# Will this change to a Trainium2 kernel pass its check?

The kernel runs 4 model parts in a row (deberta, vae, musicgen, opt350) on the 8 cores of one Trainium2 chip. It is written with Tile and Bass and kept as a source tree under src/, which a build step joins into one file. The check builds it, runs it in the instruction-level simulator with the race detector on, and compares the outputs with a reference. The source before the change passes.

## The change

~~~diff
--- a/src/common/consts.py
+++ b/src/common/consts.py
@@ -1,6 +1,7 @@
 import numpy as np
 from src.common.arena import BF, F32
 MASKED = -1.0e30
+EPS = 1e-5
 def tables():
     p = np.arange(128)
     eye = np.eye(128)
@@ -22,8 +23,9 @@
         self.eye32 = arena.place("eye32", [128, 128], F32, offset)
         self.eye = arena.place("eye", [128, 128], BF, offset + 512)
         self.ones = arena.place("ones", [128, 128], BF, offset + 768)
-        self.all32 = arena.place("tables32", [128, total], F32, offset + 1280)
-        low = -(-(offset + 1280 + 4 * total) // 32) * 32
+        self.eps = arena.place("eps", [128, 1], F32, offset + 1024)
+        self.all32 = arena.place("tables32", [128, total], F32, offset + 1056)
+        low = -(-(offset + 1056 + 4 * total) // 32) * 32
         self.all = arena.place("tables", [128, total], BF, low)
         self.eye_data = nc.inline_tensor(all_tables["eye"].astype(np.float32), name="eye_table")
         self.rest_data = nc.inline_tensor(np.concatenate([all_tables[k] for k in self.rest], 1).astype(np.float32), name="rest_table")
@@ -35,6 +37,7 @@
     def load_eye(self, stream):
         nc = self.nc
         nc.vector.memset(self.ones[:], 1.0)
+        nc.vector.memset(self.eps[:], EPS)
         stream.load(self.eye32, (self.eye32[:], self.eye_data[:, :]))
         nc.vector.tensor_copy(self.eye[:], self.eye32[:])
     def load_rest(self, stream):
--- a/src/common/norm.py
+++ b/src/common/norm.py
@@ -1,34 +1,38 @@
 from concourse import mybir
 ALU, ACT = mybir.AluOpType, mybir.ActivationFunctionType
-def normalize(k, s, z, zb, c, sq, stat, banks, eps, ready, parts, idle=None):
+def round_and_square(k, s, z, zb, sq, written):
+    s.pool.after(s.dve, written)
+    s.act.after(s.dve, written)
+    rounded = s.pool.up(k.nc.gpsimd.tensor_copy(zb, z))
+    return (s.pool, rounded), (s.act, s.act.up(k.nc.scalar.activation(sq, z, ACT.Square)))
+def normalize(k, s, z, zb, c, sq, stat, banks, ready, parts, idle=None):
     nc, (_, blocks, n) = k.nc, z.shape
     pe, act, dve = s.pe, s.act, s.dve
-    mean, var = (k.arena.bank(b)[:, 0:n] for b in banks)
+    total, squares = (k.arena.bank(b)[:, 0:n] for b in banks)
+    mean, var = stat[:, 0, :], stat[:, 1, :]
     spread = lambda ap, m: ap.unsqueeze(1).to_broadcast([128, m, n])
-    for b in range(blocks):
-        if b == 0 or ready[b] != ready[b - 1]:
-            pe.after(*ready[b])
-        mm = nc.tensor.matmul(mean, k.consts.ones[:], zb[:, b, :], start=b == 0, stop=b == blocks - 1)
-    dve.after(pe, pe.up(mm))
+    for i, (ps, source) in enumerate(((total, zb), (squares, sq))):
+        for b in range(blocks):
+            if b == 0 or ready[b] != ready[b - 1]:
+                pe.after(*ready[b][i])
+            mm = nc.tensor.matmul(ps, k.consts.ones[:], source[:, b, :], start=b == 0, stop=b == blocks - 1)
+        pe.up(mm)
     if idle:
-        idle(0)
-    for i, (b0, b1) in enumerate(parts):
-        out = nc.vector.scalar_tensor_tensor(c[:, b0:b1, :], spread(mean, b1 - b0), -1.0 / (blocks * 128), z[:, b0:b1, :], ALU.mult, ALU.add)
-        dve.up(out)
-        if i == 0:
-            act.after(dve)
-            pe.after(act, act.up(nc.scalar.activation(sq[:, b0:b1, :], c[:, b0:b1, :], ACT.Square)))
-        else:
-            dve.after(dve)
-            pe.after(dve, dve.up(nc.vector.tensor_tensor(sq[:, b0:b1, :], c[:, b0:b1, :], c[:, b0:b1, :], ALU.mult)))
-        for b in range(b0, b1):
-            mm = nc.tensor.matmul(var, k.consts.ones[:], sq[:, b, :], start=b == 0, stop=b == blocks - 1)
-    dve.after(pe, pe.up(mm))
-    if idle:
-        idle(1)
-    act.after(dve, dve.up(nc.vector.tensor_scalar(stat, var, 1.0 / (blocks * 128), eps, ALU.mult, ALU.add)))
-    act.up(nc.scalar.activation(stat, stat, ACT.Ln))
+        idle()
+    scale = 1.0 / (blocks * 128)
+    dve.after(pe, pe.n - 1)
+    dve.up(nc.vector.tensor_scalar(mean, total, scale, None, ALU.mult))
+    dve.after(dve)
+    dve.up(nc.vector.tensor_tensor(var, mean, mean, ALU.mult))
+    dve.after(pe)
+    dve.after(dve)
+    act.after(dve, dve.up(nc.vector.scalar_tensor_tensor(var, squares, scale, var, ALU.mult, ALU.subtract)))
+    act.up(nc.scalar.activation(var, var, ACT.Ln, bias=k.consts.eps[:]))
     act.after(act)
-    dve.after(act, act.up(nc.scalar.activation(stat, stat, ACT.Exp, scale=-0.5)))
-    return [dve.up(nc.vector.tensor_tensor(c[:, b0:b1, :], c[:, b0:b1, :], spread(stat, b1 - b0), ALU.mult)) for b0, b1 in parts]
+    root = act.up(nc.scalar.activation(var, var, ACT.Exp, scale=-0.5))
+    for b0, b1 in parts:
+        dve.up(nc.vector.tensor_tensor(c[:, b0:b1, :], z[:, b0:b1, :], spread(mean, b1 - b0), ALU.subtract))
+    dve.after(act, root)
+    dve.after(dve)
+    return [dve.up(nc.vector.tensor_tensor(c[:, b0:b1, :], c[:, b0:b1, :], spread(var, b1 - b0), ALU.mult)) for b0, b1 in parts]
 
--- a/src/deberta/config.py
+++ b/src/deberta/config.py
@@ -6,7 +6,6 @@
 HALF = 80
 QUERIES = 640
 WINDOW = TOKENS + 1024
-EPS = 1e-5
 VECTORS = ("b_o", "g_a", "b_a", "b_down", "g_m", "b_m", "b_up")
 SPEC = {
     "deberta_w_q": (None, ("core_a", "core_b")),
--- a/src/deberta/ffn.py
+++ b/src/deberta/ffn.py
@@ -1,15 +1,14 @@
 from concourse import mybir
 from src.common import tables
-from src.common.norm import normalize
+from src.common.norm import normalize, round_and_square
 from src.common.warm import keep_warm
-from src.deberta.config import EPS, HALF, HB, KB, MINE
+from src.deberta.config import HALF, HB, KB, MINE
 ALU, ACT = mybir.AluOpType, mybir.ActivationFunctionType
 PARTS = ((0, 3), (3, 6))
 def residual(k, s, m, bias, x, d):
     s.dve.after(s.pe)
     out = k.nc.vector.scalar_tensor_tensor(d.z[:, m, :], k.arena.bank(m)[:, 0:MINE], k.dp.col(bias, m), x[:, m, :], ALU.add, ALU.add)
-    s.act.after(s.dve, s.dve.up(out))
-    return s.act, s.act.up(k.nc.scalar.copy(d.zb[:, m, :], d.z[:, m, :]))
+    return round_and_square(k, s, d.z[:, m, :], d.zb[:, m, :], d.sq[:, m, :], s.dve.up(out))
 def scaled(k, s, d, out, gain, bias, finished):
     for engine, (b0, b1), n in zip((s.act, s.dve), PARTS, finished):
         engine.after(s.dve, n)
@@ -34,7 +33,7 @@
                 mm = nc.tensor.matmul(k.arena.bank(m)[:, 0:MINE], d.w_oB[:, j, 128 * m:128 * m + 128], slots[:, j, 160:320], start=False, stop=j == 1)
             pe.up(mm)
             ready.append(residual(k, s, m, "b_o", d.xoT, d))
-        finished = normalize(k, s, d.z, d.zb, d.work, d.sq, d.stat[:], (6, 7), EPS, ready, PARTS, lambda i: keep_warm(k, 5, (4, 20)[i]))
+        finished = normalize(k, s, d.z, d.zb, d.work, d.sq, d.stat, (6, 7), ready, PARTS, lambda: keep_warm(k, 5, 20))
         scaled(k, s, d, d.x1b, "g_a", "b_a", finished)
         s.act.last(d.x1b)
         s.dve.last(d.x1b)
@@ -42,8 +41,9 @@
         for b in range(KB):
             dve.up(nc.vector.tensor_scalar(d.x1[:, b, :], d.work[:, b, :], k.dp.col("g_a", b), k.dp.col("b_a", b), ALU.mult, ALU.add))
         s.pe.last(d.gotA, d.gotB, d.w_oA, d.w_oB, d.zb, d.sq, k.arena.psum, k.consts.ones, k.consts.eye)
-        s.act.last(d.z, d.zb, d.work, d.sq, d.stat, k.dp.cols)
-        s.dve.last(d.gotB, d.xoT, d.z, d.work, d.sq, d.stat, d.x1, k.arena.psum, k.dp.cols)
+        s.pool.last(d.z, d.zb)
+        s.act.last(d.z, d.work, d.sq, d.stat, k.dp.cols, k.consts.eps)
+        s.dve.last(d.gotB, d.xoT, d.z, d.work, d.stat, d.x1, k.arena.psum, k.dp.cols)
 def expand(k, d):
     nc = k.nc
     with k.sections.open("d_up") as s:
@@ -69,11 +69,12 @@
                 mm = nc.tensor.matmul(k.arena.bank(m)[:, 0:MINE], d.w_down[a // 6][:, a % 6, 128 * m:128 * m + 128], d.hid[:, a, :], start=a == 0, stop=a == HB - 1)
             s.pe.up(mm)
             ready.append(residual(k, s, m, "b_down", d.x1, d))
-        finished = normalize(k, s, d.z, d.zb, d.work, d.sq, d.stat[:], (6, 7), EPS, ready, PARTS, lambda i: keep_warm(k, 5, (4, 20)[i]))
+        finished = normalize(k, s, d.z, d.zb, d.work, d.sq, d.stat, (6, 7), ready, PARTS, lambda: keep_warm(k, 5, 20))
         scaled(k, s, d, d.y0T, "g_m", "b_m", finished)
         s.pe.last(*d.w_down, d.hid, d.zb, d.sq, k.arena.psum, k.consts.ones, k.consts.eye)
-        s.act.last(d.z, d.zb, d.work, d.sq, d.stat, d.y0T, k.dp.cols)
-        s.dve.last(d.z, d.work, d.sq, d.stat, d.x1, d.y0T, k.arena.psum, k.dp.cols)
+        s.pool.last(d.z, d.zb)
+        s.act.last(d.z, d.work, d.sq, d.stat, d.y0T, k.dp.cols, k.consts.eps)
+        s.dve.last(d.z, d.work, d.stat, d.x1, d.y0T, k.arena.psum, k.dp.cols)
 def turn_back(k, d):
     nc = k.nc
     with k.sections.open("d_turn_back") as s:
--- a/src/deberta/plan.py
+++ b/src/deberta/plan.py
@@ -48,7 +48,7 @@
         self.sq = at("d_sq", [128, KB, MINE], BF, o + 10_240)
         self.zb = at("d_zb", [128, KB, MINE], BF, o + 12_160)
         self.hid = at("d_hid", [128, HB, MINE], BF, o)
-        self.stat = at("d_stat", [128, MINE], F32, o + 7_680)
+        self.stat = at("d_stat", [128, 2, MINE], F32, DEBERTA_TOKENS + 11_520)
         self.y0T = at("d_y0T", [128, KB, MINE], BF, o + 8_320)
         self.y0 = at("d_y0", [HALF, 2, KB * 128], BF, o)
         self.home = at("d_home", [HALF, 8, 2, KB * 128], BF, VAE_WORK)
--- a/src/opt350/config.py
+++ b/src/opt350/config.py
@@ -1,6 +1,5 @@
 B, DIM, HID, PAST = 24, 1024, 512, 128
 KB, HB = DIM // 128, HID // 128
-EPS = 1e-5
 SCALE = 0.125
 VECTORS = ("b_q", "b_k", "b_v", "b_o", "g_a", "b_a", "b_up", "b_down", "g_m", "b_m")
 CORES = ("core_a", "core_b", "hbm")
--- a/src/opt350/plan.py
+++ b/src/opt350/plan.py
@@ -37,7 +37,7 @@
         self.sq = at("o_sq", [128, KB, B], BF, o + 2_304)
         self.zb = at("o_zb", [128, KB, B], BF, OPT_WORK + 2_400)
         self.x1b = at("o_x1b", [128, KB, B], BF, o + 2_688)
-        self.stat = at("o_stat", [128, B], F32, o + 3_072)
-        self.hid = at("o_hid", [128, HB, B], BF, o + 3_168)
+        self.stat = at("o_stat", [128, 2, B], F32, o + 3_072)
+        self.hid = at("o_hid", [128, HB, B], BF, o + 3_264)
         self.y = at("o_y", [B, DIM], BF, OPT_WORK)
 
--- a/src/opt350/tail.py
+++ b/src/opt350/tail.py
@@ -1,9 +1,8 @@
 from concourse import mybir
 from src.common.gemm import accumulate, fold_senders
-from src.common.norm import normalize
-from src.common.warm import keep_warm
+from src.common.norm import normalize, round_and_square
 from src.opt350 import attention
-from src.opt350.config import B, EPS, HB, KB
+from src.opt350.config import B, HB, KB
 ALU, ACT = mybir.AluOpType, mybir.ActivationFunctionType
 def block(a):
     return slice(128 * a, 128 * a + 128)
@@ -17,14 +16,12 @@
     return columns.unsqueeze(2).to_broadcast([128, KB, B])
 def whole(k, s, o, n, bias, gain):
     nc, dve = k.nc, s.dve
-    keep_warm(k, 7, 14)
     ps = k.arena.bank(1)[:, 0:KB * B]
     dve.after(s.pe, fold_senders(k, s, ps, o.got[n]))
-    total = lambda out: nc.vector.tensor_tensor(out[:], ps.rearrange("p (a t) -> p a t", t=B), wide(k.op.span(bias, KB)), ALU.add)
-    step = dve, dve.up(total(o.zb))
-    dve.up(total(o.z))
+    whole_sum = nc.vector.tensor_tensor(o.z[:], ps.rearrange("p (a t) -> p a t", t=B), wide(k.op.span(bias, KB)), ALU.add)
+    steps = round_and_square(k, s, o.z[:], o.zb[:], o.sq[:], dve.up(whole_sum))
     dve.after(dve)
-    normalize(k, s, o.z, o.zb, o.work, o.sq, o.stat[:], (2, 3), EPS, [step] * KB, ((0, KB),), lambda i: keep_warm(k, 7, (4, 8)[i]))
+    normalize(k, s, o.z, o.zb, o.work, o.sq, o.stat, (2, 3), [steps] * KB, ((0, KB),))
     dve.after(dve)
     dve.up(nc.vector.tensor_tensor(o.work[:], o.work[:], wide(k.op.span(gain, KB)), ALU.mult))
     dve.after(dve)
@@ -51,8 +48,9 @@
         dve.after(dve)
         parts(k, s, o, 1, lambda a: [(o.w["down"][:, b, block(a)], o.hid[:, b, :]) for b in range(HB)], o.x1)
         s.pe.last(o.w["up"], o.w["down"], o.x1b, o.hid, o.got[0], o.zb, o.sq, k.consts.eye, k.consts.ones, k.arena.psum)
-        s.act.last(o.work, o.sq, o.stat, o.hid, k.op.cols, k.arena.psum)
-        s.dve.last(o.z, o.zb, o.work, o.stat, o.x1, o.x1b, o.part[1], k.op.cols, k.arena.psum)
+        s.pool.last(o.z, o.zb)
+        s.act.last(o.z, o.sq, o.stat, o.hid, k.op.cols, k.consts.eps, k.arena.psum)
+        s.dve.last(o.z, o.work, o.stat, o.x1, o.x1b, o.part[1], k.op.cols, k.arena.psum)
 def result(k, o):
     nc = k.nc
     with k.sections.open("o_result") as s:
@@ -67,7 +65,8 @@
             copy = nc.scalar.copy if half == 0 else nc.vector.tensor_copy
             e.up(copy(o.y[:, 512 * half:512 * half + 512], ps))
         s.pe.last(o.x1b, o.got[1], o.zb, o.sq, k.consts.eye, k.consts.ones, k.arena.psum)
-        s.act.last(o.work, o.sq, o.stat, o.y, k.arena.psum)
-        s.dve.last(o.z, o.zb, o.work, o.stat, o.x1b, o.y, k.op.cols, k.arena.psum)
+        s.pool.last(o.z, o.zb)
+        s.act.last(o.z, o.sq, o.stat, o.y, k.consts.eps, k.arena.psum)
+        s.dve.last(o.z, o.work, o.stat, o.x1b, o.y, k.op.cols, k.arena.psum)
     nc.sync.dma_start(out=k.outs[3][:, :], in_=o.y[:])
 
~~~

## Review

The diff moves d_stat to DEBERTA_TOKENS + 11_520, doubles it to two rows, and widens o_stat while pushing o_hid up by 96 bytes. This look asks where DEBERTA_TOKENS, OPT_WORK and the constants region are defined, and which tiles are placed against those names.

~~~text
$ grep -rnE 'DEBERTA_TOKENS|OPT_WORK|Consts\(|CONSTS|VAE_WORK' src
src/opt350/plan.py:2:from src.common.map import OPT_DOWN, OPT_TURNED, OPT_WEIGHTS, OPT_WORK
src/opt350/plan.py:14:        o = OPT_WORK
src/opt350/plan.py:38:        self.zb = at("o_zb", [128, KB, B], BF, OPT_WORK + 2_400)
src/opt350/plan.py:42:        self.y = at("o_y", [B, DIM], BF, OPT_WORK)
src/deberta/plan.py:2:from src.common.map import DEBERTA_DOWN, DEBERTA_TOKENS, DEBERTA_UP, VAE_WORK
src/deberta/plan.py:9:        o = DEBERTA_TOKENS
src/deberta/plan.py:42:        o = DEBERTA_TOKENS
src/deberta/plan.py:54:        self.home = at("d_home", [HALF, 8, 2, KB * 128], BF, VAE_WORK)
src/vae/plan.py:2:from src.common.map import EDGES, HOME_1, VAE_WEIGHTS, VAE_WORK
src/vae/plan.py:19:        o = VAE_WORK
src/schedule.py:31:        self.consts = Consts(self.nc, self.arena, 0)
src/common/map.py:5:OPT_WORK = 33_408
src/common/map.py:10:VAE_WORK = DEBERTA_DOWN
src/common/map.py:11:DEBERTA_TOKENS = DEBERTA_DOWN + 36_864
src/common/map.py:12:OPT_DOWN = DEBERTA_TOKENS
src/common/map.py:13:OPT_TURNED = DEBERTA_TOKENS + 8_192
src/common/map.py:14:HOME_1 = DEBERTA_TOKENS + 18_432
src/common/map.py:15:DEBERTA_HEADS = DEBERTA_TOKENS + 30_720
~~~

Definitions of the map names sit in src/common/map.py lines 5 to 15; d_stat lands in the region from DEBERTA_TOKENS, where OPT_DOWN also starts, and src/deberta/plan.py line 42 sets o to the same base. Following that, which DeBERTa tiles lie at o + 11_520 to o + 12_800, given that d_stat now spans 1,280 bytes there?

~~~text
$ cat -n src/deberta/plan.py | sed -n '1,60p'
1	from src.common.arena import BF, F32
2	from src.common.map import DEBERTA_DOWN, DEBERTA_TOKENS, DEBERTA_UP, VAE_WORK
3	from src.deberta.config import HALF, HB, KB, MINE, QUERIES, TOKENS, WINDOW
4	class Plan:
5	    def __init__(self, arena):
6	        at = arena.place
7	        self.w_up = [at(f"d_w_up{i}", [128, KB, 768], BF, DEBERTA_UP + 9_216 * i) for i in range(4)]
8	        self.w_down = [at(f"d_w_down{i}", [128, 6, KB * 128], BF, DEBERTA_DOWN + 9_216 * i) for i in range(4)]
9	        o = DEBERTA_TOKENS
10	        self.xT = at("d_xT", [128, KB, TOKENS], BF, o)
11	        self.x = [at(f"d_x{i}", [128, KB * 128], BF, o + 15_360 + 1_536 * i) for i in range(10)]
12	        self.s = [at(f"d_s{i}", [128, TOKENS], F32, o + 15_360 + 5_120 * i) for i in range(2)]
13	        self.p = [at(f"d_p{i}", [128, TOKENS], BF, o + 25_600 + 2_560 * i) for i in range(2)]
14	        o += 30_720
15	        self.w_qkv = [at(f"d_w_{n}", [128, KB, 192], BF, o + 2_304 * i) for i, n in enumerate("qkv")]
16	        o += 6_912
17	        self.kT = [at(f"d_kT{i}", [128, TOKENS], BF, o + 2_560 * i) for i in range(2)]
18	        o += 5_120
19	        self.qT = [at(f"d_qT{i}", [128, QUERIES], BF, o + 1_280 * i) for i in range(2)]
20	        self.v = at("d_v", [128, TOKENS // 128, 192], BF, o + 2_560)
21	        self.mix = at("d_mix", [128, 5, 192], BF, o + 6_400)
22	        o += 8_320
23	        self.win = [at(f"d_win{h}", [128, WINDOW], BF, o + 4_608 * h) for h in range(3)]
24	        o += 13_824
25	        self.pT = [at(f"d_pT{i}", [128, 10, 128], BF, o + 2_560 * i) for i in range(2)]
26	        self.xqT = at("d_xqT", [128, KB, QUERIES], BF, o)
27	        o += 7_680
28	        self.mixA = at("d_mixA", [128, 8, HALF], BF, o)
29	        self.mixB = at("d_mixB", [128, 8, HALF], BF, o + 1_280)
30	        self.gotA = at("d_gotA", [128, 8, HALF], BF, o + 2_560)
31	        self.gotB = at("d_gotB", [128, 8, HALF], BF, o + 3_840)
32	        o += 5_120
33	        self.small = at("d_small", [128, 15, 4], F32, o)
34	        self.b_rows = at("d_b_rows", [3, 192], BF, o + 256)
35	        self.b = at("d_b", [128, 6], F32, o + 640)
36	        o += 672
37	        self.w_oA = at("d_w_oA", [128, 4, KB * 128], BF, o)
38	        self.w_oB = at("d_w_oB", [128, 2, KB * 128], BF, o + 6_144)
39	        o += 9_216
40	        self.xoT = at("d_xoT", [128, KB, MINE], BF, o)
41	        self.end = o + 1_920
42	        o = DEBERTA_TOKENS
43	        self.z = at("d_z", [128, KB, MINE], F32, o)
44	        self.work = at("d_work", [128, KB, MINE], F32, o + 3_840)
45	        self.x1 = at("d_x1", [128, KB, MINE], F32, o + 7_680)
46	        self.x1b = at("d_x1b", [128, KB, MINE], BF, o + 13_440)
47	        o += 15_360
48	        self.sq = at("d_sq", [128, KB, MINE], BF, o + 10_240)
49	        self.zb = at("d_zb", [128, KB, MINE], BF, o + 12_160)
50	        self.hid = at("d_hid", [128, HB, MINE], BF, o)
51	        self.stat = at("d_stat", [128, MINE], F32, o + 7_680)
52	        self.y0T = at("d_y0T", [128, KB, MINE], BF, o + 8_320)
53	        self.y0 = at("d_y0", [HALF, 2, KB * 128], BF, o)
54	        self.home = at("d_home", [HALF, 8, 2, KB * 128], BF, VAE_WORK)
~~~

In src/deberta/plan.py d_x1 starts at 7,680, d_x1b at 13,440, and d_xT at 0 of the DEBERTA_TOKENS base; d_stat would sit between the first two. The hazard is OPT_TURNED at base + 8,192 and the constants region, where the diff moves tables32 224 bytes lower. How far do the map regions reach, and which bound the constants at offset 0?

~~~text
$ cat -n src/common/map.py | sed -n '1,16p'
1	PARAMS = 5_376
2	EDGES = 7_424
3	VAE_WEIGHTS = 7_936
4	MUSICGEN_WORK = VAE_WEIGHTS
5	OPT_WORK = 33_408
6	DEBERTA_UP = VAE_WEIGHTS + 40_960
7	OPT_WEIGHTS = DEBERTA_UP
8	MUSICGEN_DOWN = OPT_WEIGHTS + 16_384
9	DEBERTA_DOWN = DEBERTA_UP + 36_864
10	VAE_WORK = DEBERTA_DOWN
11	DEBERTA_TOKENS = DEBERTA_DOWN + 36_864
12	OPT_DOWN = DEBERTA_TOKENS
13	OPT_TURNED = DEBERTA_TOKENS + 8_192
14	HOME_1 = DEBERTA_TOKENS + 18_432
15	DEBERTA_HEADS = DEBERTA_TOKENS + 30_720
16	MUSICGEN_WEIGHTS = DEBERTA_HEADS
~~~

The grep of the map names showed src/opt350/plan.py placing tiles from OPT_WORK at line 14 and importing OPT_TURNED. Hazards from the diff: o_stat doubled against o_hid, o_hid moved by 96 bytes, and d_stat against the tile at OPT_TURNED. Which tiles lie at those offsets, and how large are they?

~~~text
$ cat -n src/opt350/plan.py | sed -n '1,43p'
1	from src.common.arena import BF, F32
2	from src.common.map import OPT_DOWN, OPT_TURNED, OPT_WEIGHTS, OPT_WORK
3	from src.opt350.config import B, DIM, HB, HID, KB, PAST
4	class Plan:
5	    def __init__(self, arena):
6	        at, o = arena.place, OPT_WEIGHTS
7	        self.w = {n: at(f"o_w_{n}", [128, KB, 128], BF, o + 2_048 * i) for i, n in enumerate("qkv")}
8	        self.w["o"] = at("o_w_o", [128, DIM], BF, o + 6_144)
9	        self.w["up"] = at("o_w_up", [128, KB, HID], BF, o + 8_192)
10	        self.w["down"] = at("o_w_down", [128, HB, DIM], BF, OPT_DOWN)
11	        self.k_past = at("o_k_past", [128, B // 2, 2, 128], BF, o + 24_576)
12	        self.v_past = at("o_v_past", [128, B // 2, 2, 128], BF, o + 30_720)
13	        self.kT = at("o_kT", [128, B // 2, 2, 128], BF, OPT_TURNED)
14	        o = OPT_WORK
15	        self.xT = at("o_xT", [128, KB, B], BF, o)
16	        self.q = at("o_q", [128, B], F32, o + 384)
17	        self.k = at("o_k", [128, B], F32, o + 480)
18	        self.v = at("o_v", [128, B], F32, o + 576)
19	        self.q_two = at("o_q_two", [128, B, 2], F32, o + 672)
20	        self.qk = at("o_qk", [128, B, 2], F32, o + 864)
21	        self.q_diag = at("o_q_diag", [128, B, 2 * B], BF, o + 1_056)
22	        o += 3_360
23	        self.p = at("o_p", [2 * B, PAST + 1], F32, o)
24	        self.p16 = at("o_p16", [2 * B, PAST], BF, o + 544)
25	        self.pT = at("o_pT", [128, 2, 2 * B], BF, o + 1_216 + 6_912)
26	        self.new = at("o_new", [2 * B, B], F32, o + 896)
27	        self.small = at("o_small", [128, 4], F32, o + 992)
28	        self.ones = at("o_ones", [128, 1], F32, o + 1_024)
29	        self.vnew = at("o_vnew", [128, B], F32, o + 1_056)
30	        self.mix = at("o_mix", [128, B], BF, o + 1_152)
31	        self.part = [at(f"o_part{i}", [128, KB, B], BF, o + 1_216 + 384 * i) for i in range(2)]
32	        self.got = [at(f"o_got{i}", [128, 8, KB * B], BF, o + 1_984 + 3_072 * i) for i in range(2)]
33	        o += 8_320
34	        self.z = at("o_z", [128, KB, B], F32, o)
35	        self.work = at("o_work", [128, KB, B], F32, o + 768)
36	        self.x1 = at("o_x1", [128, KB, B], F32, o + 1_536)
37	        self.sq = at("o_sq", [128, KB, B], BF, o + 2_304)
38	        self.zb = at("o_zb", [128, KB, B], BF, OPT_WORK + 2_400)
39	        self.x1b = at("o_x1b", [128, KB, B], BF, o + 2_688)
40	        self.stat = at("o_stat", [128, B], F32, o + 3_072)
41	        self.hid = at("o_hid", [128, HB, B], BF, o + 3_168)
42	        self.y = at("o_y", [B, DIM], BF, OPT_WORK)
~~~

o_kT, 6,144 bytes from base + 8,192, covers d_stat's bytes 11,520 to 12,800, so the order of the models matters there; o_hid now ends at 48,544, below 48,896. Next from the diff: in src/common/consts.py, what ends the constant region, and what orders the eps memset against its readers?

~~~text
$ cat -n src/common/consts.py | sed -n '1,62p'
1	import numpy as np
2	from src.common.arena import BF, F32
3	MASKED = -1.0e30
4	def tables():
5	    p = np.arange(128)
6	    eye = np.eye(128)
7	    block16 = (p[:, None] // 16 == p[None, :] // 16).astype(float)
8	    token = 64 * (p // 32 % 2) + 32 * (p // 64) + p % 32
9	    causal = np.where(token[:, None] >= token[None, :], 0.0, MASKED)
10	    fold = (p[:, None] % 16 == np.arange(16)[None, :]).astype(float)
11	    head = (p[:, None] // 64 == np.arange(2)[None, :]).astype(float)
12	    same = (p[:, None] // 2 == np.arange(24)[None, :]).astype(float)
13	    spread = (p[:, None] % 2 == p[None, :] // 64).astype(float)
14	    return dict(eye=eye, block16=block16, causal=causal, fold=fold, head=head, same=same, spread=spread)
15	class Consts:
16	    def __init__(self, nc, arena, offset):
17	        self.nc = nc
18	        all_tables = tables()
19	        self.rest = [k for k in all_tables if k != "eye"]
20	        widths = {k: v.shape[1] for k, v in all_tables.items()}
21	        total = sum(widths[k] for k in self.rest)
22	        self.eye32 = arena.place("eye32", [128, 128], F32, offset)
23	        self.eye = arena.place("eye", [128, 128], BF, offset + 512)
24	        self.ones = arena.place("ones", [128, 128], BF, offset + 768)
25	        self.all32 = arena.place("tables32", [128, total], F32, offset + 1280)
26	        low = -(-(offset + 1280 + 4 * total) // 32) * 32
27	        self.all = arena.place("tables", [128, total], BF, low)
28	        self.eye_data = nc.inline_tensor(all_tables["eye"].astype(np.float32), name="eye_table")
29	        self.rest_data = nc.inline_tensor(np.concatenate([all_tables[k] for k in self.rest], 1).astype(np.float32), name="rest_table")
30	        at = 0
31	        for k in self.rest:
32	            setattr(self, k + "32", self.all32[:, at:at + widths[k]])
33	            setattr(self, k, self.all[:, at:at + widths[k]])
34	            at += widths[k]
35	    def load_eye(self, stream):
36	        nc = self.nc
37	        nc.vector.memset(self.ones[:], 1.0)
38	        stream.load(self.eye32, (self.eye32[:], self.eye_data[:, :]))
39	        nc.vector.tensor_copy(self.eye[:], self.eye32[:])
40	    def load_rest(self, stream):
41	        stream.load(self.all32, (self.all32[:], self.rest_data[:, :]))
42	    def cast(self):
43	        self.nc.gpsimd.tensor_copy(self.all[:], self.all32[:])
~~~

The constants file is one half of the eps question; the other is how after, up and last work on s.pool, s.act and s.dve, and pe.n. Where are those methods and the sections defined in src/, and which sections name a pool engine?

~~~text
$ grep -rnE 'def (up|after|last|open|place|bank|__enter__|__exit__|load|fold_senders|keep_warm)|s\.pool|^class |load_eye|load_rest|\.wait_ge|Act_?Func|add_dep|desync' src
src/opt350/layer.py:3:def load(k, o, *names):
src/opt350/plan.py:4:class Plan:
src/deberta/plan.py:4:class Plan:
src/deberta/attention.py:10:class Attention:
src/deberta/attention.py:15:        self.pe, self.act, self.dve, self.pool = s.pe, s.act, s.dve, s.pool
src/deberta/attention.py:157:        s.pool.last(d.small)
src/deberta/qkv.py:14:class Project:
src/musicgen/layer.py:3:def load(k, m, *names):
src/musicgen/plan.py:4:class Plan:
src/musicgen/attention.py:71:            s.pool.up(nc.gpsimd.tensor_copy(m.x[:, 512 * half:512 * half + 512], source[:]))
src/musicgen/attention.py:72:        s.pool.last(source, m.x)
src/vae/edges.py:17:def load(k, v):
src/vae/edges.py:22:    s.pool.up(k.nc.gpsimd.tensor_copy(out, src[:, :, :, 0:RUN:RUN - 1]))
src/vae/edges.py:31:    s.dve.after(s.pool)
src/vae/layer.py:5:def load(k, v, *names):
src/vae/plan.py:4:class Norm:
src/vae/plan.py:13:class Plan:
src/vae/conv.py:21:        s.pool.last(y0T, g.pay)
src/vae/conv.py:32:        edges.mask(k, s.pool, v, g, (0, 1), nc.gpsimd)
src/vae/conv.py:60:        s.pool.last(g.got, v.edge, v.picked)
src/vae/conv.py:71:        s.pool.after(s.act)
src/vae/conv.py:73:        s.pool.last(v.y, g.pay)
src/schedule.py:27:class Kernel:
src/schedule.py:69:        k.consts.load_eye(k.start)
src/schedule.py:84:        k.consts.load_rest(k.side)
src/common/params.py:2:class Params:
src/common/warm.py:1:def keep_warm(k, bank, n):
src/common/section.py:2:class Steps:
src/common/section.py:5:    def up(self, inst, by=1):
src/common/section.py:9:    def after(self, other, n=None):
src/common/section.py:11:            self.engine.wait_ge(other.sem, other.n if n is None else n)
src/common/section.py:12:    def last(self, *tensors):
src/common/section.py:15:class Sections:
src/common/section.py:20:    def open(self, name, dma=()):
src/common/section.py:27:class Section:
src/common/section.py:34:    def __enter__(self):
src/common/section.py:37:    def __exit__(self, *error):
src/common/arena.py:5:class Arena:
src/common/arena.py:12:    def place(self, name, shape, dtype, offset):
src/common/arena.py:18:    def bank(self, i, n=1):
(54 lines in all)
~~~

Constants shrink: widths 128+128+16+2+24+128 give 426 columns, ending at 2,784 + 852 = 3,636, below PARAMS 5,376. The grep pointed to src/common/section.py for after, up and open. How are semaphores reset and waited, and does a section guard unlisted tiles?

~~~text
$ cat -n src/common/section.py | sed -n '1,60p'
1	ENGINES = ("tensor", "scalar", "vector", "gpsimd", "sync")
2	class Steps:
3	    def __init__(self, engine, sem, done):
4	        self.engine, self.sem, self.done, self.n = engine, sem, done, 0
5	    def up(self, inst, by=1):
6	        inst.then_inc(self.sem, by)
7	        self.n += by
8	        return self.n
9	    def after(self, other, n=None):
10	        if n != 0:
11	            self.engine.wait_ge(other.sem, other.n if n is None else n)
12	    def last(self, *tensors):
13	        assert self.n, "nothing counted yet"
14	        self.done.setdefault((self.sem, self.n), []).extend(t if hasattr(t, "space") and hasattr(t, "ap") and not hasattr(t, "alloc_name") else t[:] for t in tensors)
15	class Sections:
16	    def __init__(self, tc, nc, sets=2):
17	        self.tc, self.nc, self.turn = tc, nc, 0
18	        self.sets = [{e: tc.alloc_semaphore(f"step_{e}_{i}") for e in ENGINES[:4]} for i in range(sets)]
19	        self.dma = {}
20	    def open(self, name, dma=()):
21	        sems = self.sets[self.turn % len(self.sets)]
22	        self.turn += 1
23	        for d in dma:
24	            if d not in self.dma:
25	                self.dma[d] = self.tc.alloc_semaphore(f"dma_{d}")
26	        return Section(self, name, sems, {d: self.dma[d] for d in dma})
27	class Section:
28	    def __init__(self, owner, name, sems, dma):
29	        self.done = {}
30	        self.guard = owner.tc.tile_critical(name=name, done=self.done)
31	        nc = owner.nc
32	        self.pe, self.act, self.dve, self.pool = (Steps(getattr(nc, e), sems[e], self.done) for e in ENGINES[:4])
33	        self.dma = {d: Steps(nc.sync, sem, self.done) for d, sem in dma.items()}
34	    def __enter__(self):
35	        self.guard.__enter__()
36	        return self
37	    def __exit__(self, *error):
38	        return self.guard.__exit__(*error)
~~~

src/common/section.py shows a section takes one of two alternating semaphore sets and hands a done map to tile_critical; no reset is shown there. The added pool counts and the eps and stat accesses depend on it. Where in lib/concourse is tile_critical implemented, and how does it treat done and semaphore values?

~~~text
$ grep -rnE 'tile_critical|sem_clear|critical.*(sem|done)|\bdone\b.*(sem|crit|count)' lib/concourse
(library or docs, not printed)
~~~

The library lines found for tile_critical are to be weighed with the memory hazard. DeBERTa's d_stat spans DEBERTA_TOKENS + 11,520 to 12,800, which is VAE_WORK + 48,384; src/vae/plan.py and src/musicgen/plan.py place tiles by offset. Which of their tiles cover those bytes?

~~~text
$ grep -rnE 'place\(|\bat\(f?"[^do]|Norm\(|import .*(VAE|MUSICGEN|HOME)|\bo \+= |\bo = ' src
src/opt350/plan.py:6:        at, o = arena.place, OPT_WEIGHTS
src/opt350/plan.py:14:        o = OPT_WORK
src/opt350/plan.py:22:        o += 3_360
src/opt350/plan.py:33:        o += 8_320
src/main.py:3:from src.musicgen.config import SPEC as MUSICGEN_SPEC
src/deberta/plan.py:2:from src.common.map import DEBERTA_DOWN, DEBERTA_TOKENS, DEBERTA_UP, VAE_WORK
src/deberta/plan.py:9:        o = DEBERTA_TOKENS
src/deberta/plan.py:14:        o += 30_720
src/deberta/plan.py:16:        o += 6_912
src/deberta/plan.py:18:        o += 5_120
src/deberta/plan.py:22:        o += 8_320
src/deberta/plan.py:24:        o += 13_824
src/deberta/plan.py:27:        o += 7_680
src/deberta/plan.py:32:        o += 5_120
src/deberta/plan.py:36:        o += 672
src/deberta/plan.py:39:        o += 9_216
src/deberta/plan.py:42:        o = DEBERTA_TOKENS
src/deberta/plan.py:47:        o += 15_360
src/musicgen/plan.py:2:from src.common.map import MUSICGEN_DOWN, MUSICGEN_WEIGHTS, MUSICGEN_WORK
src/musicgen/plan.py:6:        at, o = arena.place, MUSICGEN_WEIGHTS
src/musicgen/plan.py:7:        self.w = {n: at(f"m_w_{n}", [128, KB, 128], BF, o + 2_048 * i) for i, n in enumerate(("q", "k", "v", "cq"))}
src/musicgen/plan.py:8:        o += 8_192
src/musicgen/plan.py:9:        self.w |= {n: at(f"m_w_{n}", [128, MB, 128], BF, o + 1_536 * i) for i, n in enumerate(("ck", "cv"))}
src/musicgen/plan.py:10:        o += 3_072
src/musicgen/plan.py:11:        self.w |= {n: at(f"m_w_{n}", [128, KB, DIM], BF, o + 16_384 * i) for i, n in enumerate(("o", "co"))}
src/musicgen/plan.py:12:        o += 32_768
src/musicgen/plan.py:13:        self.w["up"] = at("m_w_up", [128, KB, HID], BF, o)
src/musicgen/plan.py:14:        self.mem = at("m_mem", [128, MEM], BF, o + 8_192)
src/musicgen/plan.py:15:        self.memT = at("m_memT", [128, MB, T], BF, o + 9_728)
src/musicgen/plan.py:16:        self.ckT = at("m_ckT", [128, T], BF, o + 11_264)
src/musicgen/plan.py:17:        self.cv = at("m_cv", [128, 128], BF, o + 11_520)
src/musicgen/plan.py:18:        self.w["down"] = at("m_w_down", [128, HB, DIM], BF, MUSICGEN_DOWN)
src/musicgen/plan.py:19:        o = MUSICGEN_WORK
src/musicgen/plan.py:20:        self.x = at("m_x", [T, DIM], F32, o)
src/musicgen/plan.py:21:        self.xn = at("m_xn", [T, DIM], BF, o + 4_096)
src/musicgen/plan.py:22:        self.hT = at("m_hT", [128, KB, T], BF, o + 6_144)
src/musicgen/plan.py:23:        o += 8_192
src/musicgen/plan.py:24:        self.qT = at("m_qT", [128, T], BF, o)
src/musicgen/plan.py:25:        self.kT = at("m_kT", [128, T], BF, o + 256)
src/musicgen/plan.py:26:        self.v = at("m_v", [128, 128], BF, o + 512)
(116 lines in all)
~~~

The library search pointed to lib/concourse/tile_rust.pyi lines 302, 673 and 849; how done is lowered stays open. The placement grep showed no musicgen base at d_stat, but cut off before src/vae/plan.py. Open: does any VAE tile cover VAE_WORK + 48,384 to 49,664, or bytes 48,448 to 48,544 where o_hid now ends?

~~~text
$ cat -n src/vae/plan.py | sed -n '1,62p'
1	from src.common.arena import BF, F32
2	from src.common.map import EDGES, HOME_1, VAE_WEIGHTS, VAE_WORK
3	from src.vae.config import DIM, KB, MINE, PAY, RUN
4	class Norm:
5	    def __init__(self, at, n, o):
6	        self.pay = at(f"v_pay{n}", [128, PAY], F32, o)
7	        self.got = at(f"v_got{n}", [128, 8, PAY], F32, o + 128)
8	        self.sums = at(f"v_sums{n}", [128, 2 * KB], F32, o + 896)
9	        self.mean = at(f"v_mean{n}", [128, 2, KB], F32, o + 928)
10	        self.t = at(f"v_t{n}", [128, 3, KB], F32, o + 960)
11	        self.a = at(f"v_a{n}", [128, KB], F32, o + 1_024)
12	        self.b = at(f"v_b{n}", [128, KB], F32, o + 1_056)
13	class Plan:
14	    def __init__(self, arena):
15	        at, o = arena.place, VAE_WEIGHTS
16	        self.w_c = [at(f"v_w_c{i}", [128, 3, KB, DIM], BF, o + 12_288 * i) for i in range(2)]
17	        o += 24_576
18	        self.w = {n: at(f"v_w_{n}", [128, KB, DIM], BF, o + 4_096 * i) for i, n in enumerate("qkvo")}
19	        o = VAE_WORK
20	        self.got_k = [at(f"v_got_k{i}", [128, 8, 2, MINE], BF, o + 4_096 * i) for i in range(2)]
21	        self.got_v = at("v_got_v", [128, 8, DIM], BF, o + 8_192)
22	        o += 16_384
23	        self.norms = [Norm(at, n, o + 1_088 * n) for n in range(3)]
24	        o += 3_264
25	        self.h = at("v_h", [128, KB, 2, RUN + 2], BF, o)
26	        self.y = at("v_y", [128, KB, MINE], F32, o + 1_056)
27	        self.x1 = at("v_x1", [128, KB, MINE], F32, o + 3_104)
28	        o += 5_152
29	        self.edge = at("v_edge", [128, 4, 32], F32, EDGES)
30	        self.picked = at("v_picked", [128, KB, 4, 32], F32, o)
31	        self.ends = at("v_ends", [128, KB, 4], F32, o + 2_048)
32	        self.valid = at("v_valid", [128, 4], F32, o + 2_112)
33	        self.b_time = at("v_b_time", [128, KB], F32, o + 2_144)
34	        self.top = at("v_top", [128, 4], F32, o + 2_176)
35	        self.q = at("v_q", [128, KB, MINE], BF, o)
36	        self.h3 = at("v_h3", [128, KB, MINE], BF, o + 1_024)
37	        o += 2_208
38	        self.kT = [at(f"v_kT{i}", [128, 2, MINE], BF, o + 512 * i) for i in range(2)]
39	        self.v = at("v_v", [128, DIM], BF, o + 1_024)
40	        self.junk = at("v_junk", [128, 2, KB, MINE], BF, o + 2_048)
41	        self.p = at("v_p", [128, 8 * MINE], BF, o + 2_048)
42	        self.pT = at("v_pT", [128, 8, MINE], BF, o + 4_096)
43	        self.mix = at("v_mix", [128, KB, MINE], BF, o + 6_144)
44	        self.y1T = at("v_y1T", [128, KB, MINE], BF, o + 7_168)
45	        self.y1 = at("v_y1", [128, DIM], BF, o + 2_048)
46	        self.odd = at("v_odd", [64, DIM], BF, o + 3_072)
47	        self.rows = at("v_rows", [128, DIM], BF, o + 8_192)
48	        self.home = at("v_home", [MINE, 8, DIM], BF, HOME_1)
~~~

The order in which the models are emitted decides whether a shared address is live. The grep pointed to src/schedule.py for the Kernel class, load_eye at 69 and load_rest at 84. In what order do the DeBERTa, OPT, musicgen and VAE stages, and their loads, run there?

~~~text
$ cat -n src/schedule.py | sed -n '27,106p'
27	class Kernel:
28	    def __init__(self, tc, ins, outs, stack):
29	        self.tc, self.nc, self.ins, self.outs = tc, tc.nc, ins, outs
30	        self.arena = Arena(tc, stack)
31	        self.consts = Consts(self.nc, self.arena, 0)
32	        self.sections = Sections(tc, self.nc)
33	        self.stream = Stream(tc, self.nc.sync, "stream", 12)
34	        self.start = Stream(tc, self.nc.scalar, "start", 2)
35	        self.side = Stream(tc, self.nc.gpsimd, "side", 4)
36	    def read_index(self):
37	        self.parity_v = self.nc.vector.partition_id() % 2
38	        self.rank_g = self.nc.gpsimd.partition_id()
39	        self.parity_g = self.rank_g % 2
40	def params(k, layer, prefix, names, slot):
41	    vectors = [(n, k.ins[prefix + n] if n != "time" else k.ins[prefix + n][0, :]) for n in names]
42	    return Params(k, layer, vectors, PARAMS + 512 * slot, k.side)
43	def between(k, m, o):
44	    musicgen.load(k, m, "down")
45	    opt350.load(k, o, "k_past")
46	    k.consts.cast()
47	    for p in (k.vp, k.mp, k.op):
48	        p.turn(7)
49	def beside_vae(k, d, e, m, o):
50	    def first():
51	        ffn.turn_back(k, d)
52	        k.stream.hold(e.norms[0].got[:])
53	        opt350.load(k, o, "v_past")
54	    def second():
55	        embed.keys_of_memory(k, m)
56	        k.stream.hold(e.norms[1].got[:])
57	        opt350.load(k, o, "q", "k", "v", "o")
58	    def fourth():
59	        k.stream.hold(e.got_v[:])
60	        opt350.load(k, o, "up")
61	    return first, second, lambda: opt_attention.turn_keys(k, o), fourth
62	def run(tc, ins, outs):
63	    with ExitStack() as stack:
64	        stack.enter_context(tc.manual_schedule())
65	        k = Kernel(tc, ins, outs, stack)
66	        nc = k.nc
67	        d, e, m, o = DebertaPlan(k.arena), VaePlan(k.arena), MusicgenPlan(k.arena), OptPlan(k.arena)
68	        k.read_index()
69	        k.consts.load_eye(k.start)
70	        deberta_load.first(k, d)
71	        tables.load(k, tables.LN_EXP)
72	        nc.gpsimd.keepalive_nop([nc.gpsimd.lower_ap(d.x[6][:])])
73	        deberta_load.second(k, d)
74	        k.stream.hold(d.win[2][:])
75	        deberta_load.third(k, d)
76	        k.dp = params(k, "d", "deberta_", DEBERTA_VECTORS, 0)
77	        vae.load(k, e, "c1")
78	        deberta.project_and_mix(k, d)
79	        k.stream.hold(d.gotB[64:128])
80	        vae.load(k, e, "c2", *"kvqo")
81	        musicgen.load(k, m, "ck", "cv", "q", "k", "v", "o", "cq")
82	        k.dp.turn(7)
83	        edges.load(k, e)
84	        k.consts.load_rest(k.side)
85	        k.vp = params(k, "v", "vae_", VAE_VECTORS, 1)
86	        k.mp = params(k, "m", "musicgen_", MUSICGEN_VECTORS, 2)
87	        k.op = params(k, "o", "opt350_", OPT_VECTORS, 3)
88	        deberta.feed_forward(k, d, lambda: musicgen.load(k, m, "mem", "co", "up"), lambda: between(k, m, o))
89	        vae.run(k, e, d.y0T, beside_vae(k, d, e, m, o))
90	        k.stream.hold(e.rows[:])
91	        opt350.load(k, o, "down")
92	        opt_attention.clear(k, o)
93	        only = dict(cond=nc.sync.partition_id() == 0)
94	        musicgen.run(k, m, e.rows, o.xT, [vae_attention.home(e), deberta.home(d)])
95	        k.stream.hold(m.got_rows[:])
96	        deberta.store_output(k, d, only)
97	        ride = m.y2[:], m.y2_mine[:], "R p c -> S (R p) c"
98	        opt350.run(k, o, lambda: mlp.fold_rows(k, m), ride, lambda: vae_attention.store_output(k, e, only))
99	        musicgen.store_output(k, m)
~~~

No VAE tile reaches d_stat's bytes: VAE_WORK tiles end near 36,224, v_home starts at base + 18,432, and turn_keys and the OPT down load come after feed_forward. o_hid meets v_w_o bytes before OPT runs. Open: do other callers use the old normalize or the dropped EPS names, and where is the activation table switched around Square?

~~~text
$ grep -rnE '\bEPS\b|normalize|tables\.load|Square|Gelu|[do]\.stat\b|tensor_scalar\(.*None|EPS =' src
src/opt350/config.py:3:EPS = 1e-5
src/opt350/tail.py:3:from src.common.norm import normalize
src/opt350/tail.py:6:from src.opt350.config import B, EPS, HB, KB
src/opt350/tail.py:27:    normalize(k, s, o.z, o.zb, o.work, o.sq, o.stat[:], (2, 3), EPS, [step] * KB, ((0, KB),), lambda i: keep_warm(k, 7, (4, 8)[i]))
src/opt350/tail.py:54:        s.act.last(o.work, o.sq, o.stat, o.hid, k.op.cols, k.arena.psum)
src/opt350/tail.py:55:        s.dve.last(o.z, o.zb, o.work, o.stat, o.x1, o.x1b, o.part[1], k.op.cols, k.arena.psum)
src/opt350/tail.py:70:        s.act.last(o.work, o.sq, o.stat, o.y, k.arena.psum)
src/opt350/tail.py:71:        s.dve.last(o.z, o.zb, o.work, o.stat, o.x1b, o.y, k.op.cols, k.arena.psum)
src/opt350/attention.py:29:        return dve.up(nc.vector.tensor_scalar(out[:], k.arena.bank(1 + i)[:, 0:B], k.op.col("b_" + n), None, ALU.add))
src/opt350/attention.py:56:    act.after(dve, dve.up(nc.vector.tensor_scalar(neg, top, -SCALE, None, ALU.mult)))
src/opt350/attention.py:60:    pe.after(dve, dve.up(nc.vector.tensor_scalar(o.p16[:], o.p[:, 0:PAST], inv, None, ALU.mult)))
src/deberta/config.py:9:EPS = 1e-5
src/deberta/attention.py:9:STEPS = ("score", "top", "neg", "exp", "turn_a", "turn_b", "keep_a", "keep_b", "mix", "out", "turn_out", "send")
src/deberta/attention.py:41:        self.at["neg"][u] = self.pool.up(self.nc.gpsimd.tensor_scalar(small[:, u, 1:2], small[:, u, 0:1], -1.0, None, ALU.mult))
src/deberta/attention.py:113:        self.at["out"][u] = self.dve.up(self.nc.vector.tensor_scalar(d.mix[:, i, 64 * h:64 * h + 64], self.mixed(u), inv, None, ALU.mult))
src/deberta/attention.py:122:        self.at["send"][u] = self.dve.up(self.nc.vector.tensor_scalar(to, ps.rearrange("p (s q) -> p s q", q=q), bias, None, ALU.add))
src/deberta/ffn.py:3:from src.common.norm import normalize
src/deberta/ffn.py:5:from src.deberta.config import EPS, HALF, HB, KB, MINE
src/deberta/ffn.py:37:        finished = normalize(k, s, d.z, d.zb, d.work, d.sq, d.stat[:], (6, 7), EPS, ready, PARTS, lambda i: keep_warm(k, 5, (4, 20)[i]))
src/deberta/ffn.py:41:        tables.load(k, tables.GELU)
src/deberta/ffn.py:45:        s.act.last(d.z, d.zb, d.work, d.sq, d.stat, k.dp.cols)
src/deberta/ffn.py:46:        s.dve.last(d.gotB, d.xoT, d.z, d.work, d.sq, d.stat, d.x1, k.arena.psum, k.dp.cols)
src/deberta/ffn.py:59:            at.append(s.act.up(nc.scalar.activation(d.hid[:, m, :], ps, ACT.Gelu_apprx_tanh, bias=k.dp.col("b_up", m))))
src/deberta/ffn.py:60:        tables.load(k, tables.LN_EXP)
src/deberta/ffn.py:72:        finished = normalize(k, s, d.z, d.zb, d.work, d.sq, d.stat[:], (6, 7), EPS, ready, PARTS, lambda i: keep_warm(k, 5, (4, 20)[i]))
src/deberta/ffn.py:75:        s.act.last(d.z, d.zb, d.work, d.sq, d.stat, d.y0T, k.dp.cols)
src/deberta/ffn.py:76:        s.dve.last(d.z, d.work, d.sq, d.stat, d.x1, d.y0T, k.arena.psum, k.dp.cols)
src/musicgen/config.py:5:EPS = 1e-5
src/musicgen/mlp.py:22:        ready = normed(k, s, m, "m", steps, lambda: tables.load(k, tables.GELU))
src/musicgen/mlp.py:34:            act.up(nc.scalar.activation(m.hid[:, b, :], bank(2 + b)[:, 0:T], ACT.Gelu_apprx_tanh))
src/musicgen/mlp.py:42:        tables.load(k, tables.LN_EXP)
src/musicgen/attention.py:5:from src.musicgen.config import EPS, KB, SCALE, T
src/musicgen/attention.py:56:    halves = rows.normalize(k, s, [(m.x[:, c], step) for c, step in zip(cols, ready)], halves, m.small, EPS, then)
src/musicgen/attention.py:67:        halves = rows.normalize(k, s, [(source[:], None)], [(source[:], m.xn[:, 0:512])], m.small, EPS)
src/vae/config.py:5:EPS = 1e-6
src/vae/layer.py:18:        tables.load(k, tables.SILU)
src/vae/conv.py:46:            tables.load(k, tables.LN_EXP)
src/vae/conv.py:84:        s.act.up(k.nc.scalar.activation(v.junk[:, 0, m, :], v.x1[:, m, :], ACT.Square, accum_out=g.pay[:, KB + m:KB + m + 1]))
src/vae/attention.py:26:            e.up(k.nc.vector.tensor_scalar(out[:, m, :], ps, b, None, ALU.add))
src/vae/attention.py:60:                e.up(nc.vector.tensor_scalar(v.kT[half][:, i, :], ps, b, None, ALU.add))
(52 lines in all)
~~~

The last grep answered both: the callers of norm.py's normalize are the three that the diff edits, musicgen uses rows.normalize with its own EPS, and src/deberta/ffn.py lines 41 and 60 switch tables after one normalize and before the next. Still open: the lowering of done in tile_critical and the cancellation in the new variance. Does the changed kernel pass the check?

## Verdict

1. The change computes variance as mean square minus squared mean, adds GpSimd rounding and Scalar squares, enlarges stat, and adds eps.
2. Memory: d_stat takes base + 11,520 to 12,800, between d_x1 and d_x1b (plan.py 45-46). o_kT covers it, but schedule.py 88-89 runs feed_forward before turn_keys. VAE_WORK tiles end below base; v_home starts at base + 18,432. o_hid ends at 48,544, below 48,896; v_w_o there is earlier VAE data. Constants end at 3,636, below 5,376.
3. Order: formerly PE waited for the rounded copy and for squares of centred values. Now it waits for pool before total and for act before squares; both wait for dve. dve waits for pe.n - 1 before total and pe.n before squares. keep_warm receives no section, so the diff's two up calls set these counts. Bank 5 is rewritten only after the pool wait.
4. Sections: section.py 12-14 records final counts; the diff adds pool.last for z and zb and act.last for eps. How tile_critical lowers done was not read; this stays open, likely harmless, since attention.py 157 uses the same pool form.
5. Interface: callers and EPS imports match. ffn.py 41 and 60 keep Square under LN_EXP.
6. The weightiest risk is d_stat's new address; step 2 closes it. Cancellation in the variance is open, likely small for these inputs.

Forecast: passes.

## The check

~~~text
tile_stack_deberta_vae_musicgen_opt350.py: 41 modules, 1904 lines
Relative error of output 0 in the simulator: 2.823e-03
Relative error of output 1 in the simulator: 3.691e-03
Relative error of output 2 in the simulator: 4.588e-03
Relative error of output 3 in the simulator: 9.437e-03
1 passed
~~~

## What the pass rests on

The verdict was right: the changed kernel passed, with output errors from 2.823e-03 to 9.437e-03. The diff's src/common/norm.py makes PE wait on a pool count before total and on an act count before squares. What does the check report when the squares matmuls wait on the pool count instead?

In normalize, ready[b][1] is the Scalar count returned by round_and_square after Square writes sq. It guards the squares matmuls, which read sq on PE. With ready[b][0] in both passes, PE waits only for GpSimd's rounded copy, and that copy itself waits for dve, not for Scalar. Nothing then orders Scalar's write of sq with PE's read, so the race detector should report the pair, likely first on d_sq in DeBERTa.

~~~diff
--- a/src/common/norm.py
+++ b/src/common/norm.py
@@ -14,7 +14,7 @@
     for i, (ps, source) in enumerate(((total, zb), (squares, sq))):
         for b in range(blocks):
             if b == 0 or ready[b] != ready[b - 1]:
-                pe.after(*ready[b][i])
+                pe.after(*ready[b][0])
             mm = nc.tensor.matmul(ps, k.consts.ones[:], source[:, b, :], start=b == 0, stop=b == blocks - 1)
         pe.up(mm)
     if idle:
~~~

Data race: the simulator's race detector stops the run with RaceCondition on d_sq, between Scalar's Square write and the PE matmul that reads it; the build itself succeeds.

~~~text
tile_stack_deberta_vae_musicgen_opt350.py: 41 modules, 1904 lines
E   concourse.bass_interp.WorkerRaceCondition: Worker process crashed during simulation: 1 (exit code 1), 2 (exit code 1), 3 (exit code 1), 4 (exit code 1), 5 (exit code 1), 6 (exit code 1), 7 (exit code 1), 8 (exit code 1)
E   Worker 1 raised bass_rust.RaceCondition: Single-core race (core 0)
E   READ(timed_kernel/d_sq_154) without proper synchronization with prior op WRITE(timed_kernel/d_sq_154) which is Activation instruction #49, but this READ is only synchronized with Activation instructions through #48.
E   Prior Instruction I-1625 : ACT Activation wait:S[Pool_88]>=2 out=[dt.bfloat16@timed_kernel/d_sq_154_set:[[960, 128], [1, 160]]] in=[dt.float32@timed_kernel/d_z_150_set:[[960, 128], [1, 160]], 0, 1, 0] func=ActivationFunctionType.Square  update:S[step_scalar_1]++1 layer=timed_kernel
E   Current Instruction I-1679 :  PE Matmult wait:S[step_gpsimd_1]>=16 out=[dt.float32@psum_set+3584:[[4096, 128], [1, 160]]] in=[dt.bfloat16@timed_kernel/d_sq_154_set:[[960, 128], [1, 160]], dt.bfloat16@timed_kernel/ones_98_set:[[128, 128], [1, 128]]] start_tensor_calc=True stop_tensor_calc=False tile_size=(128, 128) tile_position=(0, 0)  layer=timed_kernel
E   Prior WRITE AP: PhysicalAccessPattern(ap=[[960, 128], [1, 160]], offset=0, dtype=dt.bfloat16, dynamic_ap_info=None, memref='timed_kernel/d_sq_154', memsetref='timed_kernel/d_sq_154_set', shape_register=None, bass_ap=None)
E   Current READ AP: PhysicalAccessPattern(ap=[[960, 128], [1, 160]], offset=0, dtype=dt.bfloat16, dynamic_ap_info=None, memref='timed_kernel/d_sq_154', memsetref='timed_kernel/d_sq_154_set', shape_register=None, bass_ap=None)
E   Shadow view of prior WRITE:651
E   Shadow view of current READ:651
E   Prior Instruction Traceback:
E     File "test_sim_stack_deberta_vae_musicgen_opt350.py", line 1161, in test_tile_stack_deberta_vae_musicgen_opt350
E       _rtest()
E     File "test_sim_stack_deberta_vae_musicgen_opt350.py", line 867, in test_tile_stack_deberta_vae_musicgen_opt350
E       _ret = tile_stack_deberta_vae_musicgen_opt350_kernel(tc, ins, outs)
E     File "src/main.py:8, in tile_stack_deberta_vae_musicgen_opt350_kernel
E       schedule__run(tc, ins, outs)
E     File "src/schedule.py:88, in schedule__run
E       deberta_layer__feed_forward(k, d, lambda: musicgen_layer__load(k, m, "mem", "co", "up"), lambda: schedule__between(k, m, o))
E     File "src/deberta/layer.py:8, in deberta_layer__feed_forward
E       deberta_ffn__project_out(k, d)
E     File "src/deberta/ffn.py:35, in deberta_ffn__project_out
E       ready.append(deberta_ffn__residual(k, s, m, "b_o", d.xoT, d))
E     File "src/deberta/ffn.py:11, in deberta_ffn__residual
E       return common_norm__round_and_square(k, s, d.z[:, m, :], d.zb[:, m, :], d.sq[:, m, :], s.dve.up(out))
E     File "src/common/norm.py:7, in common_norm__round_and_square
E       return (s.pool, rounded), (s.act, s.act.up(k.nc.scalar.activation(sq, z, common_norm__ACT.Square)))
E   Current Instruction Traceback:
E     File "test_sim_stack_deberta_vae_musicgen_opt350.py", line 1161, in test_tile_stack_deberta_vae_musicgen_opt350
E       _rtest()
E     File "test_sim_stack_deberta_vae_musicgen_opt350.py", line 867, in test_tile_stack_deberta_vae_musicgen_opt350
E       _ret = tile_stack_deberta_vae_musicgen_opt350_kernel(tc, ins, outs)
E     File "src/main.py:8, in tile_stack_deberta_vae_musicgen_opt350_kernel
E       schedule__run(tc, ins, outs)
E     File "src/schedule.py:88, in schedule__run
E       deberta_layer__feed_forward(k, d, lambda: musicgen_layer__load(k, m, "mem", "co", "up"), lambda: schedule__between(k, m, o))
E     File "src/deberta/layer.py:8, in deberta_layer__feed_forward
E       deberta_ffn__project_out(k, d)
E     File "src/deberta/ffn.py:36, in deberta_ffn__project_out
E       finished = common_norm__normalize(k, s, d.z, d.zb, d.work, d.sq, d.stat, (6, 7), ready, deberta_ffn__PARTS, lambda: common_warm__keep_warm(k, 5, 20))
E     File "src/common/norm.py:18, in common_norm__normalize
E       mm = nc.tensor.matmul(ps, k.consts.ones[:], source[:, b, :], start=b == 0, stop=b == blocks - 1)
E   caused by RuntimeError: in instruction I-1679: OpDebugInfo(OpDebugInfoData { op_name: None, tensorizer_id: None, filename: Some("tile_stack_deberta_vae_musicgen_opt350.py"), lineno: Some(440), bass_funcname: Some("common_norm__normalize"), kernel_name: Some("test_tile_stack_deberta_vae_musicgen_opt350:timed_kernel"), 
E   (The other workers' errors are in this exception's `raised`, and on stderr.)
1 failed
~~~

## Why

In src/common/norm.py, round_and_square gives the rounding of zb to GpSimd and the writing of sq to Scalar, each with its own count, and normalize makes PE wait on ready[b][0] before reading zb and on ready[b][1] before reading sq. The changed kernel passed. With ready[b][0] used for both, the run ended in RaceCondition: worker 1 (core 0) reported the PE matmul's read of d_sq as unsynchronized with Scalar's Square write, while that matmul waited on step_gpsimd_1. This isolates the wait on Scalar's count; no run isolates d_stat's new address or the pool.last lines. In the source before the change and in the version that passed, PE's reads of sq followed waits on counts raised by the instructions that wrote it; with GpSimd's count in place of Scalar's, the check failed.

Read before the verdict: src/deberta/plan.py:1-60, src/common/map.py:1-16, src/opt350/plan.py:1-43, src/common/consts.py:1-62, src/common/section.py:1-60, src/vae/plan.py:1-62, src/schedule.py:27-106.
